# Will this change to a Trainium2 kernel pass its check?

The kernel runs 3 model parts in a row (bertl, mixerl, mpt1b) on the 8 cores of one Trainium2 chip. It is written with Tile and Bass and kept as a source tree under src/, which a build step joins into one file. The check builds it, runs it in the instruction-level simulator with the race detector on, and compares the outputs with a reference. The source before the change passes.

## The change

~~~diff
--- a/src/bertl/outproj.py
+++ b/src/bertl/outproj.py
@@ -36,7 +36,7 @@
     rows, pair = GROUPS[g][1], ROWS[g][3]
     x1T = a["x1T" + g]
     out = (lambda f: x1T[:, :, f, :]) if g == "A" else (lambda f: x1T[:, f, :])
-    for m in flip_rows(k, a["nrm" + g][:], rows, pair, out, a["cols0"], COL["g_a"], COL["b_a"], *normed):
+    for m in flip_rows(k, a["nrm" + g][:], rows, pair, [(slice(0, rows), out)], a["cols0"], COL["g_a"], COL["b_a"], *normed)[0]:
         s.ends(m, x1T, a.pairs[pair], a["cols0"])
     s.ends(s.pe.last(), a["nrm" + g], a["ident"])
 def first(k):
--- a/src/common/flip.py
+++ b/src/common/flip.py
@@ -1,28 +1,29 @@
 from src.common.ctx import ACT, ALU
-def flip_rows(k, src, rows, pair, out, cols, gain, bias, *after):
+def flip_rows(k, src, rows, pair, parts, cols, gain, bias, *after):
     nc, a, s = k.nc, k.a, k.s
-    marks = []
+    banks, full = [a.pairs[pair][:, half, : 4 * rows] for half in range(2)], []
     for half in range(2):
-        bank = a.pairs[pair][:, half, : 4 * rows]
         s.pe.wait(k.free[2 * pair + half], *after)
         for n in range(4):
             f = 4 * half + n
-            mm = nc.tensor.matmul(bank[:, n * rows : (n + 1) * rows], lhsT=src[:, f * 128 : (f + 1) * 128], rhs=a["ident"][:rows, :rows], start=True, stop=True)
-        full = s.pe.mark(mm)
-        line = s.dve if half else s.act
-        line.wait(full)
-        for n in range(4):
-            f = 4 * half + n
-            g = cols[:, gain + f : gain + f + 1] if gain is not None else None
-            b = cols[:, bias + f : bias + f + 1] if bias is not None else None
-            dst, psum = out(f), bank[:, n * rows : (n + 1) * rows]
-            if len(dst.shape) > 2:
-                psum = psum.rearrange("p (c t) -> p c t", c=dst.shape[1])
-            if half:
-                inst = nc.vector.tensor_scalar(out=dst, in0=psum, scalar1=g, scalar2=b, op0=ALU.mult, op1=ALU.add)
-            else:
-                inst = nc.scalar.activation(out=dst, in_=psum, func=ACT.Identity, bias=b, scale=g)
-        k.free[2 * pair + half] = line.mark(inst)
-        marks.append(k.free[2 * pair + half])
+            mm = nc.tensor.matmul(banks[half][:, n * rows : (n + 1) * rows], lhsT=src[:, f * 128 : (f + 1) * 128], rhs=a["ident"][:rows, :rows], start=True, stop=True)
+        full.append(s.pe.mark(mm))
+    marks = []
+    for part, out in parts:
+        marks.append([])
+        for half, line in enumerate((s.act, s.dve)):
+            line.wait(full[half])
+            for n in range(4):
+                f = 4 * half + n
+                g, b = (cols[:, c + f : c + f + 1] for c in (gain, bias))
+                dst, psum = out(f), banks[half][:, n * rows + part.start : n * rows + part.stop]
+                if len(dst.shape) > 2:
+                    psum = psum.rearrange("p (c t) -> p c t", c=dst.shape[1])
+                if half:
+                    inst = nc.vector.tensor_scalar(out=dst, in0=psum, scalar1=g, scalar2=b, op0=ALU.mult, op1=ALU.add)
+                else:
+                    inst = nc.scalar.activation(out=dst, in_=psum, func=ACT.Identity, bias=b, scale=g)
+            k.free[2 * pair + half] = line.mark(inst)
+            marks[-1].append(k.free[2 * pair + half])
     return marks
 
--- a/src/mixerl/channelnorm.py
+++ b/src/mixerl/channelnorm.py
@@ -19,10 +19,12 @@
         s.ends(m, a["x1m"], a["ot"], a["y0A"], ln, a["n1"])
 def flip(k):
     a = k.a
+    parts = [(slice(0, 64), lambda f: a["n1T0"][:, f, :]), (slice(64, 96), lambda f: a["n1T1"][:, f, :])]
     with Section(k, "flip_c") as s:
-        marks = flip_rows(k, a["n1"][:], 96, 3, lambda f: a["n1T"][:, :, f, :], a["cols1"], COL["g_c0"], COL["b_c0"])
-        for m in marks:
-            s.ends(m, a["n1T"], a.pairs[3], a["cols1"])
+        marks = flip_rows(k, a["n1"][:], 96, 3, parts, a["cols1"], COL["g_c0"], COL["b_c0"])
+        for i in range(2):
+            for m in marks[i]:
+                s.ends(m, a[f"n1T{i}"], *([a.pairs[3], a["cols1"]] if i else []))
         s.ends(s.pe.last(), a["n1"], a["ident"])
 def keep(k):
     a = k.a
--- a/src/mixerl/plan.py
+++ b/src/mixerl/plan.py
@@ -14,11 +14,12 @@
     "h1": (189952, (128, 4, 128), BF, 3, 3),
     "o2": (190976, (128, 6, 128), BF, 3, 3),
     "n1": (196096, (96, 1024), BF, 3, 3),
-    "n1T": (206848, (128, 2, 8, 48), BF, 3, 4),
-    "alln0": (88576, (128, 8, 8, 48), BF, 3, 4),
-    "alln1": (94720, (128, 8, 8, 48), BF, 3, 4),
-    "mhid0": (109056, (128, 4, 3, 128), BF, 4, 4),
-    "mhid1": (112128, (128, 4, 3, 128), BF, 4, 4),
+    "n1T0": (206848, (128, 8, 64), BF, 3, 4),
+    "n1T1": (207872, (128, 8, 32), BF, 3, 4),
+    "alln0": (88576, (128, 8, 8, 64), BF, 3, 4),
+    "alln1": (96768, (128, 8, 8, 32), BF, 3, 4),
+    "mhid0": (109056, (128, 4, 4, 128), BF, 4, 4),
+    "mhid1": (113152, (128, 4, 2, 128), BF, 4, 4),
     "y1": (204800, (96, 1024), BF, 4, 5),
 }
 for _j, _at in enumerate((67584, 69632, 71680, 77824, 133632, 135680)):
--- a/src/schedule.py
+++ b/src/schedule.py
@@ -109,27 +109,33 @@
     with Link(k, "channels", 13, [a[n][:] for n in outs]) as link:
         channelnorm.flip(k)
         for c in range(2):
-            link.gather(a[f"alln{c}"][:], a["n1T"][:, c], "R p k t -> S p R k t", hold=True)
+            link.gather(a[f"alln{c}"][:], a[f"n1T{c}"][:], "R p k t -> S p R k t", hold=True)
         channelnorm.keep(k)
-        warm(k, 26, 0)
+        warm(k, 30, 0)
         for j in range(6, 10):
             send_part(k, link, f"rp{j}", f"part{j}")
         mpt1b_loads.down(k)
         folds = iter(range(16))
+        def unit(name, n_folds):
+            if isinstance(name, tuple):
+                up(k, "cwu", f"alln{name[0]}", f"mhid{name[0]}", name[1], "mixerl")
+            else:
+                down(k, "cwd", f"mhid{name // 4}", name % 4, f"mpart{name}")
+                send_part(k, link, f"mrp{name}", f"mpart{name}")
+                copy_out(k, 0, name)
+            for _ in range(n_folds):
+                fold.fold(k, next(folds))
         for m in range(4):
-            up(k, "cwu", "alln0", "mhid0", m, "mixerl")
-            fold.fold(k, next(folds))
-        for j in range(6):
-            down(k, "cwd", f"mhid{j // 3}", j % 3, f"mpart{j}")
-            send_part(k, link, f"mrp{j}", f"mpart{j}")
-            for _ in range(3 if j < 4 else 0):
-                fold.fold(k, next(folds))
-            copy_out(k, 0, j)
-            for m in {0: (0, 1), 1: (2,), 2: (3,)}.get(j, ()):
-                up(k, "cwu", "alln1", "mhid1", m, "mixerl")
-            if j == 2:
-                secondnorm.add_up(k, "B", [6, 7, 8, 9])
+            unit((0, m), 1)
+        unit((1, 0), 1)
+        for j in range(4):
+            unit(j, 2)
+        for m in range(1, 4):
+            unit((1, m), 1)
+        secondnorm.add_up(k, "B", [6, 7, 8, 9])
         finish.begin(k, 0, [0, 1, 2])
+        unit(4, 0)
+        unit(5, 0)
         finish.finish(k, 0, [3], lambda made: norm.norm(k, made))
         norm.flip(k)
         link.gather(a["palln"][:], a["pnT"][:], "R p k t -> S p R k t", hold=True)
~~~

## Review

The diff reorders the unit calls, raises warm from 26 to 30 and splits n1T and the channel tiles 64/32. This read of src/schedule.py around the hunk asks what stands before and after the changed block.

~~~text
$ cat -n src/schedule.py | sed -n '86,165p'
86	        secondnorm.add_up(k, "A", [0, 1, 2, 3, 4], residual=True)
87	        up(k, "wu", "allxB", "hidB", 1, "bertl")
88	        secondnorm.add_up(k, "A", [5])
89	        secondnorm.second_norm(k, "A")
90	        tokennorm.norm(k)
91	        link.scatter(a["ht"][:], a["h"][:], "R (j q) (S c) -> S (R q) j c", S=8, q=16)
92	        for m in range(2, 4):
93	            up(k, "wu", "allxB", "hidB", m, "bertl")
94	        warm(k, 4, 0)
95	        for j in (6, 7):
96	            down(k, "wd", "hidB", j - 6, f"part{j}")
97	        warm(k, 14, 0)
98	        tokenmix.up(k)
99	        tokenmix.down(k)
100	        link.scatter(a["ot"][:], a["o2"][:], "R (S q) j c -> S (j q) (R c)", hold=True, S=8, q=16)
101	        rows_out(k, link, 0, 0, 6, a["y0A"][:])
102	        for j in (8, 9):
103	            down(k, "wd", "hidB", j - 6, f"part{j}")
104	        warm(k, 12, 0)
105	        channelnorm.norm(k)
106	def third_link(k):
107	    a = k.a
108	    outs = ("alln0", "alln1", *(f"mrp{j}" for j in range(6)), *(f"rp{j}" for j in range(6, 10)), "palln")
109	    with Link(k, "channels", 13, [a[n][:] for n in outs]) as link:
110	        channelnorm.flip(k)
111	        for c in range(2):
112	            link.gather(a[f"alln{c}"][:], a["n1T"][:, c], "R p k t -> S p R k t", hold=True)
113	        channelnorm.keep(k)
114	        warm(k, 26, 0)
115	        for j in range(6, 10):
116	            send_part(k, link, f"rp{j}", f"part{j}")
117	        mpt1b_loads.down(k)
118	        folds = iter(range(16))
119	        for m in range(4):
120	            up(k, "cwu", "alln0", "mhid0", m, "mixerl")
121	            fold.fold(k, next(folds))
122	        for j in range(6):
123	            down(k, "cwd", f"mhid{j // 3}", j % 3, f"mpart{j}")
124	            send_part(k, link, f"mrp{j}", f"mpart{j}")
125	            for _ in range(3 if j < 4 else 0):
126	                fold.fold(k, next(folds))
127	            copy_out(k, 0, j)
128	            for m in {0: (0, 1), 1: (2,), 2: (3,)}.get(j, ()):
129	                up(k, "cwu", "alln1", "mhid1", m, "mixerl")
130	            if j == 2:
131	                secondnorm.add_up(k, "B", [6, 7, 8, 9])
132	        finish.begin(k, 0, [0, 1, 2])
133	        finish.finish(k, 0, [3], lambda made: norm.norm(k, made))
134	        norm.flip(k)
135	        link.gather(a["palln"][:], a["pnT"][:], "R p k t -> S p R k t", hold=True)
136	def fourth_link(k):
137	    a = k.a
138	    every = [k.every[0][768:1280, :], k.every[1][:, :], k.every[2][:, :]]
139	    secondnorm.second_norm(k, "B")
140	    with Link(k, "mpt", 18, [a[f"prp{i}"][:] for i in range(8)] + every) as link:
141	        warm(k, 16, 0)
142	        for m in range(8):
143	            k.stream.drip()
144	            mlp.up(k, a[f"pwu{m // 4}"], a["palln"], a["phid"], m, None, 0, wm=m % 4)
145	            if m == 1:
146	                finish.finish(k, 1, [4, 5])
147	                rows_out(k, link, 0, 6, 10, a["y0B"][:])
148	                rows_out(k, link, 1, 0, 6, a["y1"][:])
149	        copies = iter([*((0, j) for j in range(6, 10)), *((1, j) for j in range(6))])
150	        for i, (g, n) in enumerate(mpt1b.PIECES):
151	            for _ in range(2 if i < 5 else 0):
152	                copy_out(k, *next(copies))
153	            mlp.down(k, a[f"pwd{n}"], a["phid"], g, a[f"ppart{i}"])
154	            link.scatter(a[f"prp{i}"][:], a[f"ppart{i}"][:], "R (S x) n -> S (R x) n", S=8)
155	            if i >= mpt1b.LAG:
156	                finish_piece(k, link, i - mpt1b.LAG)
157	        for i in range(len(mpt1b.PIECES) - mpt1b.LAG, len(mpt1b.PIECES)):
158	            finish_piece(k, link, i)
159	def finish_piece(k, link, i):
160	    g, n = mpt1b.PIECES[i]
161	    mpt1b_finish.finish(k, i)
162	    send_piece(k, link, g, n, k.a[f"y2_{i}"])
163	    if n >= 2:
164	        store_pieces(k, g, slice(0, 1536) if n == 2 else slice(1536, 2048))
~~~

Lines 109-135 show one link, "channels", holding both alln gathers, and line 117 calling mpt1b_loads.down before the reordered block. The tile names changed, so this grep asks where else alln, mhid, n1T, flip_rows or the cwu and cwd weights are named in src.

~~~text
$ grep -rnE 'alln|mhid|n1T|flip_rows|"cwu|"cwd|mpart|mrp|keep_c|def (warm|up|down|send_part|copy_out|rows_out)\b|pwu|pwd|"y1"' src
src/mpt1b/norm.py:6:    x, ln = a["y1"], a["ln6"]
src/mpt1b/plan.py:3:    "palln": (127488, (128, 8, 8, 32), BF, 4, 5),
src/mpt1b/plan.py:11:    PLAN[f"pwd{_i}"] = (_at, (128, 8, 512), BF, 4, 5)
src/mpt1b/plan.py:13:    PLAN[f"pwu{_i}"] = (150016 + 16384 * _i, (128, 16, 512), BF, 2, 5)
src/mpt1b/fold.py:7:    w, tmp = a[f"pwu{h}"], a[f"fold{i % 2}"]
src/mpt1b/finish.py:9:        nc.tensor.matmul(bank, lhsT=odd, rhs=a["y1"][:64, n % 2 * 512 : n % 2 * 512 + 512], start=True, stop=False)
src/mpt1b/finish.py:14:        s.ends(full, a["ident"], a["y1"], a["s16"], a[f"prp{i}"])
src/mpt1b/loads.py:1:def up(k):
src/mpt1b/loads.py:3:        k.stream.later(k.a[f"pwu{i}"], k.ins["mpt1b_w_up"], 512 * i)
src/mpt1b/loads.py:4:def down(k):
src/mpt1b/loads.py:6:        k.stream.later(k.a[f"pwd{i}"], k.ins["mpt1b_w_down"], 512 * i)
src/bertl/outproj.py:4:from src.common.flip import flip_rows
src/bertl/outproj.py:39:    for m in flip_rows(k, a["nrm" + g][:], rows, pair, out, a["cols0"], COL["g_a"], COL["b_a"], *normed):
src/schedule.py:41:def up(k, w, x, hid, m, layer):
src/schedule.py:45:def down(k, w, hid, j, part):
src/schedule.py:48:def send_part(k, link, dst, src):
src/schedule.py:108:    outs = ("alln0", "alln1", *(f"mrp{j}" for j in range(6)), *(f"rp{j}" for j in range(6, 10)), "palln")
src/schedule.py:112:            link.gather(a[f"alln{c}"][:], a["n1T"][:, c], "R p k t -> S p R k t", hold=True)
src/schedule.py:120:            up(k, "cwu", "alln0", "mhid0", m, "mixerl")
src/schedule.py:123:            down(k, "cwd", f"mhid{j // 3}", j % 3, f"mpart{j}")
src/schedule.py:124:            send_part(k, link, f"mrp{j}", f"mpart{j}")
src/schedule.py:129:                up(k, "cwu", "alln1", "mhid1", m, "mixerl")
src/schedule.py:135:        link.gather(a["palln"][:], a["pnT"][:], "R p k t -> S p R k t", hold=True)
src/schedule.py:144:            mlp.up(k, a[f"pwu{m // 4}"], a["palln"], a["phid"], m, None, 0, wm=m % 4)
src/schedule.py:148:                rows_out(k, link, 1, 0, 6, a["y1"][:])
src/schedule.py:153:            mlp.down(k, a[f"pwd{n}"], a["phid"], g, a[f"ppart{i}"])
src/common/flip.py:2:def flip_rows(k, src, rows, pair, out, cols, gain, bias, *after):
src/common/warm.py:2:def warm(k, n, pair):
src/common/output.py:2:def rows_out(k, link, i, first, last, src):
src/common/output.py:8:def copy_out(k, i, j):
src/common/mlp.py:6:def up(k, w, x, hid, m, cols, col, wm=None):
src/common/mlp.py:22:def down(k, w, hid, j, part):
src/mixerl/tokenmix.py:4:def up(k):
src/mixerl/tokenmix.py:16:def down(k):
src/mixerl/channelnorm.py:3:from src.common.flip import flip_rows
src/mixerl/channelnorm.py:23:        marks = flip_rows(k, a["n1"][:], 96, 3, lambda f: a["n1T"][:, :, f, :], a["cols1"], COL["g_c0"], COL["b_c0"])
src/mixerl/channelnorm.py:25:            s.ends(m, a["n1T"], a.pairs[3], a["cols1"])
src/mixerl/plan.py:5:    "cwu": (18432, (128, 8, 512), BF, 0, 4),
src/mixerl/plan.py:6:    "cwd": (26624, (128, 4, 1024), BF, 0, 4),
src/mixerl/plan.py:17:    "n1T": (206848, (128, 2, 8, 48), BF, 3, 4),
(52 lines in all)
~~~

The grep points to loads.py lines 3-6 queuing pwu and pwd on k.stream, and to mpt1b/plan.py line 11 placing pwd for steps 4 to 5. Does any pwd address overlap the resized alln, mhid or n1T ranges? This reads src/mpt1b/plan.py.

~~~text
$ cat -n src/mpt1b/plan.py | sed -n '1,40p'
1	from src.common.ctx import BF, F32
2	PLAN = {
3	    "palln": (127488, (128, 8, 8, 32), BF, 4, 5),
4	    "fold0": (137728, (128, 512), F32, 4, 4),
5	    "fold1": (139776, (128, 512), F32, 4, 4),
6	    "phid": (96768, (128, 8, 2, 128), BF, 5, 5),
7	    "pn": (117248, (96, 1024), BF, 5, 5),
8	    "pnT": (119296, (128, 8, 32), BF, 5, 5),
9	}
10	for _i, _at in enumerate((187904, 196096, 51200, 59392)):
11	    PLAN[f"pwd{_i}"] = (_at, (128, 8, 512), BF, 4, 5)
12	for _i in range(2):
13	    PLAN[f"pwu{_i}"] = (150016 + 16384 * _i, (128, 16, 512), BF, 2, 5)
14	for _i in range(8):
15	    PLAN[f"prp{_i}"] = (100864 + 1024 * _i, (128, 512), BF, 5, 5)
16	    PLAN[f"ppart{_i}"] = (109056 + 1024 * _i, (128, 512), BF, 5, 5)
17	    PLAN[f"y2_{_i}"] = (67584 + 1024 * _i, (16, 512), BF, 5, 5)
~~~

The stream queues pwd and the unit order changed, so what each drip does matters. When does a queued load get issued, and what does it wait for? This reads src/common/stream.py, the module that k.stream in loads.py likely names.

~~~text
$ cat -n src/common/stream.py | sed -n '1,75p'
1	HEAD, BODY, DRIP = 12, 4, 2
2	class Stream:
3	    def __init__(self, k):
4	        self.k, self.n, self.ring, self.waiting = k, 0, None, []
5	        self.rings = {n: [k.tc.alloc_semaphore(f"load{n}_{i}") for i in range(n)] for n in (HEAD, BODY, DRIP)}
6	        self.turns = dict.fromkeys(self.rings, 0)
7	        self.gate_sem, self.gates = k.tc.alloc_semaphore("gate"), 0
8	        self.use(HEAD)
9	    def use(self, ring):
10	        self.ring = ring
11	    def _next(self, ring, n=1):
12	        at = self.turns[ring]
13	        self.turns[ring] += n
14	        return [(at + i) % ring for i in range(n)]
15	    def load(self, tensor, parts, queue=None):
16	        k = self.k
17	        sem = self.rings[self.ring][self._next(self.ring)[0]]
18	        self.n += 1
19	        with k.tc.tile_critical(name=f"load{self.n}", done={(sem, 16 * len(parts)): [tensor[:]]}):
20	            for out, src in parts:
21	                (queue or k.nc.sync).dma_start(out=out, in_=src).then_inc(sem, 16)
22	    def _pieces(self, tensor, src, c0):
23	        kt, m = tensor.shape[1], tensor.shape[2]
24	        rows = src[:, c0 : c0 + m].rearrange("(k p) m -> p k m", p=128)
25	        step = max(1, 1024 // m)
26	        return [(tensor[:, i : i + step, :], rows[:, i : i + step, :]) for i in range(0, kt, step)]
27	    def weight(self, tensor, src, c0=0):
28	        k, ring, pieces = self.k, self.rings[self.ring], self._pieces(tensor, src, c0)
29	        counts, done = [0] * len(ring), {}
30	        self.n += 1
31	        with k.tc.tile_critical(name=f"load{self.n}", done=done):
32	            for r, (out, rows) in zip(self._next(self.ring, len(pieces)), pieces):
33	                if counts[r]:
34	                    k.nc.sync.wait_ge(ring[r], counts[r])
35	                k.nc.sync.dma_start(out=out, in_=rows).then_inc(ring[r], 16)
36	                counts[r] += 16
37	            done.update({(ring[r], c): [tensor[:]] for r, c in enumerate(counts) if c})
38	    def row(self, tensor, src):
39	        self.load(tensor, [(tensor[:], src[:].unsqueeze(0).broadcast_to(list(tensor.shape)))])
40	    def later(self, tensor, src, c0=0):
41	        self.waiting += [(tensor, *piece) for piece in self._pieces(tensor, src, c0)]
42	    def drip(self, n=1):
43	        k = self.k
44	        for tensor, out, src in self.waiting[:n]:
45	            sem = self.rings[DRIP][self._next(DRIP)[0]]
46	            self.n += 1
47	            self.gates += 1
48	            with k.tc.tile_critical(name=f"load{self.n}", done={(sem, 16): [tensor[:]]}):
49	                k.nc.tensor.nop().then_inc(self.gate_sem, 1)
50	                k.nc.sync.wait_ge(self.gate_sem, self.gates)
51	                k.nc.sync.dma_start(out=out, in_=src).then_inc(sem, 16)
52	        del self.waiting[:n]
~~~

pwd tiles lie at 187904, 196096, 51200 and 59392, outside the resized ranges (alln 88576 to 100864, mhid 109056 to 115200, n1T 206848 to 208384). In stream.py lines 42-52 each drip takes one of two semaphores and a tensor-engine gate. Where is drip called, so which reordered calls issue loads?

~~~text
$ grep -rnE 'drip\(|\.later\(|loads\.(up|down)|stream\.use|def (fold|down|up|warm|matmul)|k\.free\b|HEAD|BODY|DRIP' src
src/mpt1b/fold.py:4:def fold(k, i):
src/mpt1b/loads.py:1:def up(k):
src/mpt1b/loads.py:3:        k.stream.later(k.a[f"pwu{i}"], k.ins["mpt1b_w_up"], 512 * i)
src/mpt1b/loads.py:4:def down(k):
src/mpt1b/loads.py:6:        k.stream.later(k.a[f"pwd{i}"], k.ins["mpt1b_w_down"], 512 * i)
src/bertl/inproj.py:11:        s.pe.wait(k.free[i])
src/bertl/inproj.py:19:            k.free[i] = s.dve.mark(nc.vector.tensor_copy(out=dst, in_=src))
src/bertl/inproj.py:22:            k.free[i] = s.act.mark(nc.scalar.copy(out=dst, in_=src))
src/bertl/inproj.py:23:        k.xt_ready[j].append(k.free[i])
src/bertl/inproj.py:34:        s.pe.wait(k.free[i], *(m for j in range(5 if c0 else 3) for m in k.xt_ready[5 * b + j]))
src/bertl/inproj.py:50:        k.free[i] = [k.qk_ready[b, 0], k.qk_ready[b, 1]]
src/bertl/inproj.py:57:        s.pe.wait(k.free[i], *(m for j in range(5) for m in k.xt_ready[5 * b + j]))
src/bertl/inproj.py:68:        k.free[i] = s.dve.mark(nc.vector.tensor_tensor(out=dst, in0=src, in1=bias, op=ALU.add))
src/bertl/inproj.py:69:        k.v_ready[b] = k.free[i]
src/bertl/probs.py:13:    s.pe.wait(k.free[2 * i], *(k.row_ready[5 * b + t] for t in range(t0, t0 + n)))
src/bertl/probs.py:18:    k.free[2 * i] = k.free[2 * i + 1] = e
src/bertl/probs.py:24:    s.pe.wait(e, k.free[bank], k.free[bank + 1], k.v_ready[b])
src/bertl/probs.py:44:        k.free[bank + h] = k.rec_free = s.dve.mark(nc.vector.tensor_tensor(out=out[hp], in0=i0, in1=i1, op=ALU.mult))
src/bertl/outproj.py:26:    k.free[2 * pair] = k.free[2 * pair + 1] = m
src/bertl/attention.py:9:    k.free[7] = s.dve.mark(nc.vector.tensor_copy(out=a["cols0"][:], in_=out))
src/bertl/attention.py:10:    s.act.wait(k.free[7])
src/bertl/attention.py:11:    s.dve.wait(k.free[7])
src/bertl/attention.py:54:            s.ends(k.free[bank], a.pairs[bank // 2])
src/bertl/attention.py:55:            s.ends(k.free[bank + 1], a.pairs[bank // 2])
src/bertl/scores.py:10:            s.pe.wait(k.free[6 + h], k.qk_ready[b, h])
src/bertl/scores.py:21:            k.free[6 + h] = s.dve.mark(nc.vector.tensor_reduce(out=out, in_=src, axis=AX.X, op=ALU.max))
src/bertl/scores.py:23:    s.dve.wait(k.free[6], k.free[7])
src/bertl/scores.py:31:    s.pe.wait(k.free[i], neg)
src/bertl/scores.py:38:    k.free[i] = line.mark(copy(out=a["q1"][0:1, cols], in_=a.bank(i)[0:1, : n * 128]))
src/bertl/scores.py:40:        k.row_ready[t] = k.free[i]
src/schedule.py:33:        k.stream.use(stream.BODY)
src/schedule.py:41:def up(k, w, x, hid, m, layer):
src/schedule.py:42:    k.stream.drip()
src/schedule.py:45:def down(k, w, hid, j, part):
src/schedule.py:46:    k.stream.drip()
src/schedule.py:70:        mpt1b_loads.up(k)
src/schedule.py:117:        mpt1b_loads.down(k)
src/schedule.py:143:            k.stream.drip()
src/common/flip.py:7:        s.pe.wait(k.free[2 * pair + half], *after)
src/common/flip.py:25:        k.free[2 * pair + half] = line.mark(inst)
(51 lines in all)
~~~

The grep of definitions pointed to src/schedule.py lines 41-48 for the wrappers up, down and send_part. What do these do with drips and parts when the order of calls changes?

~~~text
$ cat -n src/schedule.py | sed -n '1,80p'
1	from src.bertl import config as bertl
2	from src.bertl import loads as bertl_loads
3	from src.bertl import outproj, residual, secondnorm
4	from src.bertl import plan as bertl_plan
5	from src.bertl.attention import attention
6	from src.common import consts, mlp, plan, stream
7	from src.common.arena import Arena, plan_of
8	from src.common.ctx import BF, Ctx
9	from src.common.exchange import Link
10	from src.common.output import copy_out, rows_out, send_piece, store_pieces
11	from src.common.section import Sems
12	from src.common.warm import warm
13	from src.mixerl import channelnorm, finish, tokenmix, tokennorm
14	from src.mixerl import config as mixerl
15	from src.mixerl import loads as mixerl_loads
16	from src.mixerl import plan as mixerl_plan
17	from src.mpt1b import config as mpt1b
18	from src.mpt1b import finish as mpt1b_finish
19	from src.mpt1b import fold, norm
20	from src.mpt1b import loads as mpt1b_loads
21	from src.mpt1b import plan as mpt1b_plan
22	def run(tc, ins, outs):
23	    k = Ctx(tc, ins, outs)
24	    k.a = Arena(tc.nc, plan_of([plan.PLAN, bertl_plan.PLAN, mixerl_plan.PLAN, mpt1b_plan.PLAN]))
25	    k.sems, k.stream = Sems(tc), stream.Stream(k)
26	    k.every = [tc.nc.dram_tensor(f"every{i}", list(o.shape), BF) for i, o in enumerate(outs)]
27	    with tc.manual_schedule():
28	        tc.nc.scalar.preload_act_table_set("natural_log_exp_and_others")
29	        bertl_loads.head(k)
30	        consts.matrices(k)
31	        k.pid = tc.nc.sync.partition_id()
32	        bertl_loads.own_rows(k)
33	        k.stream.use(stream.BODY)
34	        bertl_loads.rest(k)
35	        bertl_loads.vectors(k, "vecs1", mixerl.VECS)
36	        mixerl_loads.weights(k)
37	        first_link(k)
38	        second_link(k)
39	        third_link(k)
40	        fourth_link(k)
41	def up(k, w, x, hid, m, layer):
42	    k.stream.drip()
43	    cols, col = ("cols0", bertl.COL["b_up"]) if layer == "bertl" else ("cols1", mixerl.COL["b_c0up"])
44	    mlp.up(k, k.a[w], k.a[x], k.a[hid], m, k.a[cols], col)
45	def down(k, w, hid, j, part):
46	    k.stream.drip()
47	    mlp.down(k, k.a[w], k.a[hid], j, k.a[part])
48	def send_part(k, link, dst, src):
49	    link.scatter(k.a[dst][:], k.a[src][:], "R (S q) n -> S (R q) n", S=8)
50	def first_link(k):
51	    a = k.a
52	    with Link(k, "attention", 4, [a[n][:] for n in ("recvA", "recvB", "allxA0", "allxA1")]) as link:
53	        residual.residual(k)
54	        residual.biases(k)
55	        attention(k)
56	        link.scatter(a["recvA"][:], a["mixA"][:], "R p S t -> S p R t")
57	        k.nc.scalar.preload_act_table_set("gelu_apprx_tanh_and_others")
58	        link.scatter(a["recvB"][:], a["mixB"][:], "R p S t -> S p R t")
59	        warm(k, 8, 0)
60	        outproj.first(k)
61	        consts.columns(k, "vecs1", "cols1", 0)
62	        warm(k, 24, 0)
63	        for c in range(2):
64	            link.gather(a[f"allxA{c}"][:], a["x1TA"][:, c], "R p k t -> S p R k t", hold=c == 0)
65	def second_link(k):
66	    a = k.a
67	    outs = [a[n][:] for n in ("allxB", *(f"rp{j}" for j in range(6)), "ht", "ot")]
68	    with Link(k, "tokens", 10, [*outs, k.every[0][0:768, :]]) as link:
69	        outproj.norm_b(k)
70	        mpt1b_loads.up(k)
71	        for m in range(4):
72	            up(k, "wu", "allxA0", "hidA0", m, "bertl")
73	        outproj.flip_b(k)
74	        link.gather(a["allxB"][:], a["x1TB"][:], "R p k t -> S p R k t")
75	        residual.keep(k, "A")
76	        for j in range(6):
77	            down(k, "wd", f"hidA{j // 3}", j % 3, f"part{j}")
78	            if j == 0:
79	                up(k, "wu", "allxA1", "hidA1", 0, "bertl")
80	            send_part(k, link, f"rp{j}", f"part{j}")
~~~

The grep of definitions pointed to src/common/mlp.py lines 6 and 22. How do up and down map the groups of 128 tokens and choose banks, for 64 and 32 tokens per core?

~~~text
$ cat -n src/common/mlp.py | sed -n '1,50p'
1	from src.common.ctx import ACT
2	from src.common.section import Section
3	def _pair(k):
4	    k.unit = (k.unit + 1) % 2
5	    return k.unit
6	def up(k, w, x, hid, m, cols, col, wm=None):
7	    nc, a = k.nc, k.a
8	    i = _pair(k)
9	    wm = m if wm is None else wm
10	    kt, n = x.shape[2], 8 * x.shape[3]
11	    with Section(k, "up") as s:
12	        bank = a.pairs[i][:, 0, :n]
13	        for f in range(kt):
14	            mm = nc.tensor.matmul(bank, lhsT=w[:, f, wm * 128 : (wm + 1) * 128], rhs=x[:, :, f, :], start=f == 0, stop=f == kt - 1)
15	        full = s.pe.mark(mm)
16	        s.act.wait(full)
17	        out = hid[:, m].rearrange("p j (r q) -> p r j q", q=16)
18	        b = cols[:, col + m : col + m + 1] if cols is not None else 0.0
19	        e = s.act.mark(nc.scalar.activation(out=out, in_=bank.rearrange("p (r j q) -> p r j q", r=8, q=16), func=ACT.Gelu_apprx_tanh, bias=b))
20	        s.ends(full, w, x)
21	        s.ends(e, a.pairs[i], hid, *([cols] if cols is not None else []))
22	def down(k, w, hid, j, part):
23	    nc, a = k.nc, k.a
24	    i = _pair(k)
25	    kt = hid.shape[1]
26	    with Section(k, "down") as s:
27	        for n in range(part.shape[1] // 512):
28	            bank = a.pairs[i][:, n, :]
29	            for f in range(kt):
30	                mm = nc.tensor.matmul(bank, lhsT=hid[:, f, j, :], rhs=w[:, f, n * 512 : (n + 1) * 512], start=f == 0, stop=f == kt - 1)
31	            full = s.pe.mark(mm)
32	            out = part[:, n * 512 : (n + 1) * 512]
33	            s.act.wait(full)
34	            s.ends(s.act.mark(nc.scalar.copy(out=out, in_=bank)), a.pairs[i], part)
35	        s.ends(full, w, hid)
~~~

mlp.py line 17 maps group j to 16 tokens per core, so 64 and 32 tokens give 4 and 2 groups; drips before line 117 number at least 16 wrappers. Since add_up(B) moves from after the block's drip 11 to after its drip 12, who else lies at pwd and the resized addresses? This grep asks for the plan entries.

~~~text
$ grep -rnE '^ +"[a-zA-Z0-9_]+": \([0-9]+, |PLAN\[|enumerate\(\(' src
src/mpt1b/plan.py:3:    "palln": (127488, (128, 8, 8, 32), BF, 4, 5),
src/mpt1b/plan.py:4:    "fold0": (137728, (128, 512), F32, 4, 4),
src/mpt1b/plan.py:5:    "fold1": (139776, (128, 512), F32, 4, 4),
src/mpt1b/plan.py:6:    "phid": (96768, (128, 8, 2, 128), BF, 5, 5),
src/mpt1b/plan.py:7:    "pn": (117248, (96, 1024), BF, 5, 5),
src/mpt1b/plan.py:8:    "pnT": (119296, (128, 8, 32), BF, 5, 5),
src/mpt1b/plan.py:10:for _i, _at in enumerate((187904, 196096, 51200, 59392)):
src/mpt1b/plan.py:11:    PLAN[f"pwd{_i}"] = (_at, (128, 8, 512), BF, 4, 5)
src/mpt1b/plan.py:13:    PLAN[f"pwu{_i}"] = (150016 + 16384 * _i, (128, 16, 512), BF, 2, 5)
src/mpt1b/plan.py:15:    PLAN[f"prp{_i}"] = (100864 + 1024 * _i, (128, 512), BF, 5, 5)
src/mpt1b/plan.py:16:    PLAN[f"ppart{_i}"] = (109056 + 1024 * _i, (128, 512), BF, 5, 5)
src/mpt1b/plan.py:17:    PLAN[f"y2_{_i}"] = (67584 + 1024 * _i, (16, 512), BF, 5, 5)
src/bertl/probs.py:41:    for h, src in enumerate((b0, b1)):
src/bertl/plan.py:3:    "part": (4384, (128, 10, 2, 2), F32, 0, 1),
src/bertl/plan.py:4:    "bv": (4544, (128, 128), BF, 0, 0),
src/bertl/plan.py:5:    "wo": (34816, (128, 8, 1024), BF, 0, 1),
src/bertl/plan.py:6:    "hi": (34816, (96, 1024), BF, 2, 3),
src/bertl/plan.py:7:    "lo": (36864, (96, 1024), BF, 2, 3),
src/bertl/plan.py:8:    "hidB": (38912, (128, 4, 4, 128), BF, 3, 3),
src/bertl/plan.py:9:    "wu": (51200, (128, 8, 512), BF, 0, 3),
src/bertl/plan.py:10:    "wd": (59392, (128, 4, 1024), BF, 0, 3),
src/bertl/plan.py:11:    "recvA": (86016, (128, 8, 96), BF, 0, 1),
src/bertl/plan.py:12:    "recvB": (87552, (128, 8, 64), BF, 0, 1),
src/bertl/plan.py:13:    "y0B": (86016, (64, 1024), BF, 4, 5),
src/bertl/plan.py:14:    "allxA0": (88576, (128, 8, 8, 48), BF, 0, 2),
src/bertl/plan.py:15:    "allxA1": (94720, (128, 8, 8, 48), BF, 0, 2),
src/bertl/plan.py:16:    "allxB": (100864, (128, 8, 8, 64), BF, 1, 3),
src/bertl/plan.py:17:    "xT0": (129536, (128, 8, 640), BF, 0, 0),
src/bertl/plan.py:18:    "xT1": (139776, (128, 8, 640), BF, 0, 0),
src/bertl/plan.py:19:    "s": (133632, (128, 1024), F32, 1, 2),
src/bertl/plan.py:20:    "t": (137728, (128, 1024), F32, 1, 3),
src/bertl/plan.py:21:    "s2": (141824, (128, 1024), F32, 1, 4),
src/bertl/plan.py:22:    "x1TA": (145920, (128, 2, 8, 48), BF, 1, 1),
src/bertl/plan.py:23:    "t2": (145920, (128, 1024), F32, 2, 4),
src/bertl/plan.py:24:    "wq": (150016, (128, 8, 128), BF, 0, 0),
src/bertl/plan.py:25:    "wk": (152064, (128, 8, 128), BF, 0, 0),
src/bertl/plan.py:26:    "wv": (154112, (128, 8, 128), BF, 0, 0),
src/bertl/plan.py:27:    "q0": (156160, (128, 1280), BF, 0, 1),
src/bertl/plan.py:28:    "q1": (158720, (128, 1280), BF, 0, 1),
src/bertl/plan.py:29:    "k0": (161280, (128, 1280), BF, 0, 1),
(99 lines in all)
~~~

pwd2 and pwd3 lie over wu and wd, which the plan ends at step 3, so add_up(B) is not shown as their owner. The Link in schedule.py comes from src/common/exchange.py, and alln0 now also spans old allxA1 bytes: how do gather, scatter and hold send and wait?

~~~text
$ cat -n src/common/exchange.py | sed -n '1,80p'
1	from src.common import layout
2	class Link:
3	    def __init__(self, k, name, sends, outs):
4	        self.k, self.name, self.n = k, name, 0
5	        self.guard = k.tc.collective(replica_groups=layout.GROUPS, shared_outs=outs, sems=sends)
6	    def __enter__(self):
7	        self.cc = self.guard.__enter__()
8	        self.k.link = self
9	        return self
10	    def __exit__(self, *exc):
11	        assert exc[0] or self.n == len(self.cc.sems), (self.name, self.n)
12	        return self.guard.__exit__(*exc)
13	    def take(self):
14	        self.n += 1
15	        return self.cc.sems[self.n - 1]
16	    def _send(self, out, in_, hold, **word):
17	        sem = self.take()
18	        inc = self.cc.remote_dma_broadcast_einops(out, in_, remote_sem=sem, **word)
19	        self.cc.wait_inc(sem, inc, acquire=[out], block_collective=hold)
20	    def scatter(self, out, in_, pattern, hold=False, **sizes):
21	        self._send(out, in_, hold, rearrange=pattern, sizes=sizes or None)
22	    def gather(self, out, in_, pattern, hold=False, **sizes):
23	        self._send(out, in_, hold, repeat=pattern, sizes=sizes or None)
~~~

finish.begin at schedule.py line 132 now precedes two units that use pairs 0 and 1. Which banks and tiles does src/mixerl/finish.py hold between begin and finish, and how does it index mrp?

~~~text
$ cat -n src/mixerl/finish.py | sed -n '1,70p'
1	from src.common.ctx import ALU
2	from src.common.section import Section
3	PARTS = ((range(0, 4), slice(0, 64), 2), (range(4, 6), slice(64, 96), 2))
4	def add_up(k, part, tiles):
5	    nc, a, s = k.nc, k.a, k.s
6	    every, rows, pair = PARTS[part]
7	    marks = []
8	    for n in range(2):
9	        for j in tiles:
10	            bank, rhs = a.pairs[pair][rows, n, :], a[f"mrp{j}"][:, n * 512 : (n + 1) * 512]
11	            mm = nc.tensor.matmul(bank, lhsT=a["selA"][:, j, rows], rhs=rhs, start=j == every[0], stop=j == every[-1])
12	        marks.append(s.pe.mark(mm))
13	    s.ends(marks[1], a["selA"], *(a[f"mrp{j}"] for j in tiles))
14	    return marks
15	def begin(k, part, tiles):
16	    with Section(k, f"begin_m{part}") as s:
17	        s.ends(add_up(k, part, tiles)[1], k.a.pairs[PARTS[part][2]])
18	def finish(k, part, tiles, then=None):
19	    nc, a = k.nc, k.a
20	    _, rows, pair = PARTS[part]
21	    with Section(k, f"finish_m{part}") as s:
22	        made, marks = add_up(k, part, tiles), []
23	        for n in range(2):
24	            c = slice(n * 512, (n + 1) * 512)
25	            s.dve.wait(made[n])
26	            m = s.dve.mark(nc.vector.tensor_tensor(out=a["y1"][rows, c], in0=a.pairs[pair][rows, n, :], in1=a["x1m"][rows, c], op=ALU.add))
27	            marks.append(m)
28	        s.ends(m, a["x1m"], a.pairs[pair])
29	        s.ends(then(marks) if then else m, a["y1"])
~~~

The reordered folds read pwu, and flip now marks twice per engine. How does a section keep its marks? This grep prints src/common/section.py.

~~~text
$ grep -rnE . src/common/section.py
1:class Line:
2:    def __init__(self, section, eng, sem):
3:        self.section, self.eng, self.sem, self.n, self.seen = section, eng, sem, 0, {}
4:    def mark(self, inst):
5:        inst.then_inc(self.sem, 1)
6:        self.n += 1
7:        return self, self.n
8:    def wait(self, *marks):
9:        for m in marks:
10:            if isinstance(m, list):
11:                self.wait(*m)
12:            elif m is not None and m[0].section is self.section and self.seen.get(m[0], 0) < m[1]:
13:                self.eng.wait_ge(m[0].sem, m[1])
14:                self.seen[m[0]] = m[1]
15:    def last(self):
16:        return (self, self.n) if self.n else None
17:class Sems:
18:    def __init__(self, tc):
19:        names = ("pe", "act", "dve", "pool")
20:        self.sets = [{n: tc.alloc_semaphore(f"{n}_{i}") for n in names} for i in range(3)]
21:        self.turn = 0
22:    def take(self):
23:        self.turn += 1
24:        return self.sets[self.turn % len(self.sets)]
25:class Section:
26:    def __init__(self, k, name):
27:        self.k, self.name = k, name
28:    def __enter__(self):
29:        nc, sems = self.k.nc, self.k.sems.take()
30:        self.pe = Line(self, nc.tensor, sems["pe"])
31:        self.act = Line(self, nc.scalar, sems["act"])
32:        self.dve = Line(self, nc.vector, sems["dve"])
33:        self.pool = Line(self, nc.gpsimd, sems["pool"])
34:        self.done = {}
35:        self.k.s = self
36:        self.guard = self.k.tc.tile_critical(name=self.name, done=self.done)
37:        self.guard.__enter__()
38:        return self
39:    def ends(self, mark, *tensors):
40:        if mark[0].section is self:
(47 lines in all)
~~~

section.py rotates three semaphore sets with counts from zero; its print stops at line 40 of 47. finish.py holds pair 2 from begin to finish, while mlp.py units alternate pairs 0 and 1. Do the rp or part addresses collide now that down 3 precedes add_up(B)?

~~~text
$ grep -rnE '^ +PLAN\[|^for _|: \([0-9]+, .*, [0-9], 4\),|: \([0-9]+, .*[F32], [34], [345]\),|^PARTS|^GROUPS|^ROWS|^def add_up|class Arena|assert ' src
src/mpt1b/plan.py:3:    "palln": (127488, (128, 8, 8, 32), BF, 4, 5),
src/mpt1b/plan.py:4:    "fold0": (137728, (128, 512), F32, 4, 4),
src/mpt1b/plan.py:5:    "fold1": (139776, (128, 512), F32, 4, 4),
src/mpt1b/plan.py:10:for _i, _at in enumerate((187904, 196096, 51200, 59392)):
src/mpt1b/plan.py:11:    PLAN[f"pwd{_i}"] = (_at, (128, 8, 512), BF, 4, 5)
src/mpt1b/plan.py:12:for _i in range(2):
src/mpt1b/plan.py:13:    PLAN[f"pwu{_i}"] = (150016 + 16384 * _i, (128, 16, 512), BF, 2, 5)
src/mpt1b/plan.py:14:for _i in range(8):
src/mpt1b/plan.py:15:    PLAN[f"prp{_i}"] = (100864 + 1024 * _i, (128, 512), BF, 5, 5)
src/mpt1b/plan.py:16:    PLAN[f"ppart{_i}"] = (109056 + 1024 * _i, (128, 512), BF, 5, 5)
src/mpt1b/plan.py:17:    PLAN[f"y2_{_i}"] = (67584 + 1024 * _i, (16, 512), BF, 5, 5)
src/bertl/secondnorm.py:5:def add_up(k, g, js, residual=False):
src/bertl/config.py:3:GROUPS = {"A": (range(6), 96), "B": (range(6, 10), 64)}
src/bertl/config.py:7:ROWS = {"A": ("s", "t", 0, 3), "B": ("s2", "t2", 1, 2)}
src/bertl/plan.py:8:    "hidB": (38912, (128, 4, 4, 128), BF, 3, 3),
src/bertl/plan.py:13:    "y0B": (86016, (64, 1024), BF, 4, 5),
src/bertl/plan.py:21:    "s2": (141824, (128, 1024), F32, 1, 4),
src/bertl/plan.py:23:    "t2": (145920, (128, 1024), F32, 2, 4),
src/bertl/plan.py:45:    "y0A": (209408, (96, 1024), BF, 2, 4),
src/bertl/plan.py:47:for _i, _n in enumerate(("bo", "ga", "ba", "gm", "bm", "bd")):
src/bertl/plan.py:48:    PLAN["r_" + _n] = (67584 + 2048 * _i, (96, 1024), BF, 0, 4 if _n in ("gm", "bm") else 2)
src/bertl/plan.py:49:for _i in range(4):
src/bertl/plan.py:50:    PLAN[f"p{_i}"] = (109056 + 2048 * _i, (128, 2, 512), BF, 1, 1)
src/bertl/plan.py:53:for _j in range(10):
src/bertl/plan.py:54:    PLAN[f"x{_j}"] = (109056 + 2048 * _j, (128, 1024), BF, 0, 0)
src/bertl/plan.py:55:for _j in range(6):
src/bertl/plan.py:56:    PLAN[f"part{_j}"] = (109056 + 2048 * _j, (128, 1024), BF, 2, 3)
src/bertl/plan.py:57:    PLAN[f"rp{_j}"] = (121344 + 2048 * _j, (128, 1024), BF, 1, 3)
src/bertl/plan.py:58:for _j in range(4):
src/bertl/plan.py:59:    PLAN[f"part{6 + _j}"] = (43008 + 2048 * _j, (128, 1024), BF, 3, 4)
src/bertl/plan.py:60:    PLAN[f"rp{6 + _j}"] = (100864 + 2048 * _j, (128, 1024), BF, 4, 4)
src/common/arena.py:9:            assert name not in plan, name
src/common/arena.py:18:        assert off % 32 == 0 and off + size <= SIZE, (name, off, size)
src/common/arena.py:25:            assert last < first2 or last2 < first, f"{name} [{lo}, {hi}) and {name2} [{lo2}, {hi2}) share bytes in one phase"
src/common/arena.py:26:class Arena:
src/common/plan.py:13:for _i in range(8):
src/common/plan.py:14:    PLAN[f"ln{_i}"] = (3616 + 96 * _i, (128, 24), F32, 0, 5)
src/common/layout.py:4:GROUPS = [list(range(CORES))]
src/common/exchange.py:11:        assert exc[0] or self.n == len(self.cc.sems), (self.name, self.n)
src/build.py:87:            assert isinstance(n.ctx, ast.Load) and n.lineno == n.end_lineno, f"{at}: not supported"
(63 lines in all)
~~~

The last lines showed rp6-rp9 at 100864 to 109056, between alln1 and mhid0, and part6-part9 at 43008 to 51200, clear of both; arena.py line 25 asserts on shared bytes. They did not show the mrp addresses or the pair of secondnorm.add_up. Does the changed kernel pass the check?

## Verdict

1. The change splits the channel gather 64/32, regroups mhid 4/2, marks flip_c twice per engine, and moves units 4 and 5 behind finish.begin.
2. Memory: alln0 is 88576 to 96768, alln1 ends at 100864, where rp6 begins; mhid0 and mhid1 fill 109056 to 115200, n1T0 and n1T1 206848 to 208384. arena.py line 25 asserts against overlap in one phase, and the outer bounds are unchanged. Closed.
3. Values: mlp.py line 17 gives 16 tokens per core to each group, so 64 rows make groups 0-3 and 32 rows groups 4-5, as PARTS in mixerl/finish.py expects. Closed.
4. Folds: 4 + 1 + 4*2 + 3 = 16. The up and down calls in third_link stay 14, plus the drips at line 143, for pwd. Closed for counts.
5. PSUM: begin holds partial sums in pair 2 (finish.py line 3); units 4 and 5 use pairs 0 and 1 (mlp.py lines 3-5). Closed. The pair of secondnorm.add_up was not read, but its order before begin is kept.
6. Flip semaphores: n1T0 ends on the first marks, n1T1, pair 3 and cols1 on the second ones. The counts only rise in the section; down also ends its part on two act marks. How a semaphore's count carries over from one section to the next was not read: open, likely harmless.
7. Queue order: drips 10 and 11 still precede add_up(B), drip 12 now does too, and pwd2 and pwd3 replace wu and wd, which end at phase 3. Copy queues were not read: open. The semaphore in step 6 weighs most and likely holds.

Forecast: passes.

## The check

~~~text
tile_stack_bertl_mixerl_mpt1b.py: 40 modules, 1296 lines
Relative error of output 0 in the simulator: 3.111e-03
Relative error of output 1 in the simulator: 4.729e-03
Relative error of output 2 in the simulator: 5.479e-03
1 passed
~~~

## What the pass rests on

The check passed with all three outputs within tolerance, so the open semaphore step held. The diff made flip_c end n1T0 and n1T1 on different marks. How does Section.ends turn a mark into a done entry, and does anything check that all marks are covered?

~~~text
$ cat -n src/common/section.py | sed -n '36,50p'
36	        self.guard = self.k.tc.tile_critical(name=self.name, done=self.done)
37	        self.guard.__enter__()
38	        return self
39	    def ends(self, mark, *tensors):
40	        if mark[0].section is self:
41	            self.done.setdefault((mark[0].sem, mark[1]), []).extend(t[:] for t in tensors)
42	    def __exit__(self, *exc):
43	        if exc[0] is None:
44	            for line in (self.pe, self.act, self.dve, self.pool):
45	                if line.n:
46	                    self.done.setdefault((line.sem, line.n), [])
47	        return self.guard.__exit__(*exc)
~~~

Section.ends feeds the done argument of tile_critical. Where does lib/concourse/tile.py handle done or clear semaphores?

~~~text
$ grep -rnE 'done\b|def tile_critical|sem_clear|clear_sem' lib/concourse/tile.py
(library or docs, not printed)
~~~

The changed channelnorm.py holds the loop over marks[i] that orders the two gathers. What are its exact lines now, and which tensors does each end mark cover?

~~~text
$ cat -n src/mixerl/channelnorm.py | sed -n '18,40p'
18	            m = norms.center(k, s.dve, a["n1"][:, c], a["x1m"][:, c], mean, r, m)
19	        s.ends(m, a["x1m"], a["ot"], a["y0A"], ln, a["n1"])
20	def flip(k):
21	    a = k.a
22	    parts = [(slice(0, 64), lambda f: a["n1T0"][:, f, :]), (slice(64, 96), lambda f: a["n1T1"][:, f, :])]
23	    with Section(k, "flip_c") as s:
24	        marks = flip_rows(k, a["n1"][:], 96, 3, parts, a["cols1"], COL["g_c0"], COL["b_c0"])
25	        for i in range(2):
26	            for m in marks[i]:
27	                s.ends(m, a[f"n1T{i}"], *([a.pairs[3], a["cols1"]] if i else []))
28	        s.ends(s.pe.last(), a["n1"], a["ident"])
29	def keep(k):
30	    a = k.a
31	    with Section(k, "keep_m") as s:
32	        m = s.dve.mark(k.nc.vector.tensor_tensor(out=a["x1m"][:], in0=a["x1m"][:], in1=a["r_bcd"][:], op=ALU.add))
33	        s.ends(m, a["x1m"], a["r_bcd"])
~~~

Each call of Section.ends files its tensors under one pair of semaphore and count, and lines 42-46 of section.py add the final count with no tensor where no call has filed it. The grep of lib/concourse/tile.py pointed only to docstring lines 633, 650 and 2281. Does the gather of n1T1 need the second marks?

In flip_c, n1T1 ends on marks[1], the marks after the scalar and vector engines write rows 64 to 96. That is what makes the second gather of third_link wait for them. The patch moves n1T1 to marks[0], which follow rows 0 to 64 alone, and leaves pair 3 and cols1 on marks[1] and the final counts in Section.__exit__. The send of n1T1 may then read its source while the eight writes of part 1 are unordered with it.

~~~diff
--- a/src/mixerl/channelnorm.py
+++ b/src/mixerl/channelnorm.py
@@ -24,7 +24,7 @@
         marks = flip_rows(k, a["n1"][:], 96, 3, parts, a["cols1"], COL["g_c0"], COL["b_c0"])
         for i in range(2):
             for m in marks[i]:
-                s.ends(m, a[f"n1T{i}"], *([a.pairs[3], a["cols1"]] if i else []))
+                s.ends(m, *([a.pairs[3], a["cols1"]] if i else [a["n1T0"], a["n1T1"]]))
         s.ends(s.pe.last(), a["n1"], a["ident"])
 def keep(k):
     a = k.a
~~~

The build should succeed and the run should fail with a data race: likely RaceCondition on n1T1, between a scalar or vector engine write in flip_c and the read by the second gather's send.

~~~text
tile_stack_bertl_mixerl_mpt1b.py: 40 modules, 1296 lines
E   concourse.bass_interp.WorkerRaceCondition: Worker process crashed during simulation: 1 (exit code 1), 2 (exit code 1), 3 (exit code 1), 4 (exit code 1), 6 (exit code 1), 7 (exit code 1), 8 (exit code 1)
E   Worker 1 raised bass_rust.RaceCondition: Single-core race (core 0)
E   READ(timed_kernel/n1T1_2191) without proper synchronization with prior op WRITE(timed_kernel/n1T1_2191) which is Activation instruction #117, but this READ is only synchronized with Activation instructions through #116.
E   Prior Instruction I-2192 : ACT Activation out=[dt.bfloat16@timed_kernel/n1T1_2191_set:[[256, 128], [1, 32]]] in=[dt.float32@pair3_set+64:[[1024, 128], [1, 32]], dt.float32@timed_kernel/cols1_1217_set+18:[[46, 128], [1, 1]], dt.float32@timed_kernel/cols1_1217_set+10:[[46, 128], [1, 1]], 0] func=ActivationFunctionType.Identity  layer=timed_kernel
E   Current Instruction I-2207 :  PL RemoteDMABroadcastHostgenTriggerAnt wait:S[collective_4_88]>=32 out=[dt.bfloat16@timed_kernel/alln1_2156_set:[[2048, 128], [1, 2048]]] in=[dt.bfloat16@timed_kernel/n1T1_2191_set:[[256, 128], [1, 256]]] contiguous_bytes=512 remote_sem=137 remote_sem_name=collective_5_88 local_sem_update=SyncUpdate(sync_type='semaphore', id=152, ant_name='DMAHOSTGEN2_88', update_mode='sem-add-imm', update_value=16, update_reg=None) src_stride_d=0 src_stride_i=262144 src_stride_j=0 dst_stride_s=512 dst_stride_i=262144 dst_stride_j=0 dim_i=128 dim_j=1 dst_shared=False cce=0 cce_dtype=0 replica_group_size=8 port_peer_only=False  layer=timed_kernel
E   Prior WRITE AP: PhysicalAccessPattern(ap=[[256, 128], [1, 32]], offset=0, dtype=dt.bfloat16, dynamic_ap_info=None, memref='timed_kernel/n1T1_2191', memsetref='timed_kernel/n1T1_2191_set', shape_register=None, bass_ap=None)
E   Current READ AP: PhysicalAccessPattern(ap=[[256, 128], [1, 256]], offset=0, dtype=dt.bfloat16, dynamic_ap_info=None, memref='timed_kernel/n1T1_2191', memsetref='timed_kernel/n1T1_2191_set', shape_register=None, bass_ap=None)
E   Shadow view of prior WRITE:1285
E   Shadow view of current READ:1317
E   Prior Instruction Traceback:
E     File "test_sim_stack_bertl_mixerl_mpt1b.py", line 1161, in test_tile_stack_bertl_mixerl_mpt1b
E       _rtest()
E     File "test_sim_stack_bertl_mixerl_mpt1b.py", line 867, in test_tile_stack_bertl_mixerl_mpt1b
E       _ret = tile_stack_bertl_mixerl_mpt1b_kernel(tc, ins, outs)
E     File "src/main.py:6, in tile_stack_bertl_mixerl_mpt1b_kernel
E       schedule__run(tc, ins, outs)
E     File "src/schedule.py:39, in schedule__run
E       schedule__third_link(k)
E     File "src/schedule.py:110, in schedule__third_link
E       mixerl_channelnorm__flip(k)
E     File "src/mixerl/channelnorm.py:24, in mixerl_channelnorm__flip
E       marks = common_flip__flip_rows(k, a["n1"][:], 96, 3, parts, a["cols1"], mixerl_config__COL["g_c0"], mixerl_config__COL["b_c0"])
E     File "src/common/flip.py:25, in common_flip__flip_rows
E       inst = nc.scalar.activation(out=dst, in_=psum, func=common_ctx__ACT.Identity, bias=b, scale=g)
E   Current Instruction Traceback:
E     File "test_sim_stack_bertl_mixerl_mpt1b.py", line 1161, in test_tile_stack_bertl_mixerl_mpt1b
E       _rtest()
E     File "test_sim_stack_bertl_mixerl_mpt1b.py", line 867, in test_tile_stack_bertl_mixerl_mpt1b
E       _ret = tile_stack_bertl_mixerl_mpt1b_kernel(tc, ins, outs)
E     File "src/main.py:6, in tile_stack_bertl_mixerl_mpt1b_kernel
E       schedule__run(tc, ins, outs)
E     File "src/schedule.py:39, in schedule__run
E       schedule__third_link(k)
E     File "src/schedule.py:112, in schedule__third_link
E       link.gather(a[f"alln{c}"][:], a[f"n1T{c}"][:], "R p k t -> S p R k t", hold=True)
E     File "src/common/exchange.py:23, in gather
E       self._send(out, in_, hold, repeat=pattern, sizes=sizes or None)
E     File "src/common/exchange.py:18, in _send
E       inc = self.cc.remote_dma_broadcast_einops(out, in_, remote_sem=sem, **word)
E     File "concourse/tile.py", line 989, in remote_dma_broadcast_einops
...
E     File "concourse/bass.py", line 830, in remote_dma_broadcast_einops
E   caused by RuntimeError: in instruction I-2207: OpDebugInfo(OpDebugInfoData { op_name: None, tensorizer_id: None, filename: Some("tile_stack_bertl_mixerl_mpt1b.py"), lineno: Some(390), bass_funcname: Some("common_exchange__Link._send"), kernel_name: Some("test_tile_stack_bertl_mixerl_mpt1b:timed_kernel"), 
E   (The other workers' errors are in this exception's `raised`, and on stderr.)
1 failed
~~~

## Why

In src/mixerl/channelnorm.py, flip_c files n1T0 under marks[0] and n1T1 under marks[1]; src/common/flip.py takes each mark after the four writes of that part on that engine. The changed kernel passed. With n1T1 moved to marks[0], Worker 1 raised RaceCondition: the second gather's send read n1T1 while synchronized with Activation instructions only through #116, and the write was #117. That run isolates the filing of n1T1, not the 64/32 regrouping, the reordered units and folds, or finish.begin ahead of units 4 and 5.

In these runs, the channel gathers held where each sent tile was filed under marks taken after its last flip_c write on each writing engine, and failed with a data race where n1T1 was filed under earlier marks.

Read before the verdict: src/schedule.py:86-165, src/mpt1b/plan.py:1-40, src/common/stream.py:1-75, src/schedule.py:1-80, src/common/mlp.py:1-50, src/common/exchange.py:1-80, src/mixerl/finish.py:1-70.
